# Will this change to a Trainium2 kernel pass its check?

The kernel runs 3 model parts in a row (whispe, codegen350, persimmon) on the 8 cores of one Trainium2 chip. It is written with Tile and Bass and kept as a source tree under src/, which a build step joins into one file. The check builds it, runs it in the instruction-level simulator with the race detector on, and compares the outputs with a reference. The source before the change passes.

## The change

~~~diff
--- a/src/codegen350/flow.py
+++ b/src/codegen350/flow.py
@@ -11,7 +11,7 @@
 from src.persimmon import enter as enter3
 from src.persimmon.merge import Merge
 from src.whispe import finish as finish1
-WEIGHTS = 25.0
+WEIGHTS = 23.5
 def run(kit):
     kit.arena.stage("codegen350.run")
     with Channel(kit, finish1.buffers(kit) + buffers(kit) + enter3.buffers(kit), 4) as channel:
@@ -29,14 +29,14 @@
     span = lambda j: (j * BLOCK, BLOCK)
     keys, first = qkv.Turned(kit, attend.SHAPE, qkv.K, 0, TOKENS), qkv.Turned(kit, attend.SHAPE, qkv.Q, *span(FIRST))
     last, values = qkv.Turned(kit, attend.SHAPE, qkv.Q, *span(LAST)), qkv.Values(kit, attend.SHAPE, qkv.V, 0, TOKENS)
-    out += [gate] + keys.ops(0, turn.puts) + first.ops(1, turn.puts) + values.ops(4, turn.puts) + last.ops(20, turn.puts)
+    out += [gate] + keys.ops(0, turn.puts) + first.ops(1, turn.puts) + values.ops(4, turn.puts) + last.ops(20, turn.puts, 0.3)
     one, zero = attend.block(kit, FIRST), attend.block(kit, LAST)
     ups = [Up(kit, FIRST), Up(kit, LAST)]
     downs = [Down(kit, j, channel) for j in (FIRST, LAST)]
     enter = enter3.Enter(kit, channel)
     out += one.ops(2, [values.last], keys.puts + first.puts)
     out += ups[0].ops(9, 0.0, None, one.exps, turn.puts)
-    out += downs[0].ops(11, 0.0, ups[0].gelus + [one.last])
+    out += downs[0].ops(11, 0.0, ups[0].gelus[:1] + [one.last])
     out += enter.ops(12, downs[0].sent)
     out += zero.ops(20, [values.last], keys.puts + last.puts, ups[0].gelus)
     out += ups[1].ops(24, 0.1, ups[0], zero.exps, ())
--- a/src/codegen350/qkv.py
+++ b/src/codegen350/qkv.py
@@ -3,6 +3,7 @@
 from src.common.planner import ACT, DVE, PE, Op, act, dve, pe
 from src.common.softmax import ROWS
 Q, K, V = range(3)
+PER = 2
 class Projection:
     def __init__(self, kit, shape, i, first, n):
         self.kit, self.shape, self.i, self.n = kit, shape, i, n
@@ -10,13 +11,18 @@
     def weight(self, k):
         at = (self.i * KT + k) * P
         return self.kit.stream.get("codegen350.qkvo")[:, at : at + P]
-    def matmuls(self):
-        self.ps = self.kit.ps("codegen350.scores", self.shape.scores, (P, self.n))
-        for k in range(KT):
+    def matmuls(self, part):
+        if part == 0:
+            self.ps = self.kit.ps("codegen350.scores", self.shape.scores, (P, self.n))
+        for k in range(part * PER, (part + 1) * PER):
             rhs = self.kit.live.h[:, k, self.span]
             self.kit.nc.tensor.matmul(self.ps[:], lhsT=self.weight(k), rhs=rhs, start=k == 0, stop=k == KT - 1)
-    def op(self, rank, needs):
-        return Op(PE, pe(*[self.n] * KT), self.matmuls, list(needs), rank, pool="scores")
+    def parts(self, rank, needs, patience):
+        out = []
+        for part in range(KT // PER):
+            after = out[-1:] + needs[part * PER : (part + 1) * PER]
+            out.append(Op(PE, pe(*[self.n] * PER), lambda part=part: self.matmuls(part), after, rank, patience, None if part else "scores"))
+        return out
 class Turned(Projection):
     def angles(self):
         kit = self.kit
@@ -32,24 +38,26 @@
         (lo, hi), live = ROWS[h], self.kit.live
         out = (live.q if self.i == Q else live.k)[h][lo:hi, self.span]
         (self.kit.nc.vector.tensor_copy if h else self.kit.nc.scalar.copy)(out, self.out[lo:hi, :])
-    def ops(self, rank, needs):
-        mm = self.op(rank, needs)
-        by = Op(DVE, dve(self.n, 2), self.angles, [mm], rank, frees=[mm])
+    def ops(self, rank, needs, patience=0.0):
+        mm = self.parts(rank, needs, patience)
+        by = Op(DVE, dve(self.n, 2), self.angles, mm[-1:], rank, frees=mm[:1])
         add = Op(PE, pe(self.n, self.n), self.add, [by], rank, pool="keys")
         self.puts = [Op(DVE if h else ACT, dve(self.n) if h else act(self.n), lambda h=h: self.put(h), [add], rank, frees=[add]) for h in range(2)]
-        return [mm, by, add] + self.puts
+        return [*mm, by, add] + self.puts
 class Values(Projection):
-    def matmuls(self):
-        self.ps = self.kit.ps("codegen350.scores", self.shape.scores, (P, TILES, 2, HEAD))
-        for t in range(TILES):
-            for k in range(KT):
-                lhs = self.kit.live.h[:, k, t * P : (t + 1) * P]
-                self.kit.nc.tensor.matmul(self.ps[:, t], lhsT=lhs, rhs=self.weight(k), start=k == 0, stop=k == KT - 1)
+    def matmuls(self, t):
+        if t == 0:
+            self.ps = self.kit.ps("codegen350.scores", self.shape.scores, (P, TILES, 2, HEAD))
+        for k in range(KT):
+            lhs = self.kit.live.h[:, k, t * P : (t + 1) * P]
+            self.kit.nc.tensor.matmul(self.ps[:, t], lhsT=lhs, rhs=self.weight(k), start=k == 0, stop=k == KT - 1)
     def put(self):
         out, src = self.kit.live.v[:].rearrange("p t h e -> p (t h) e"), self.ps[:].rearrange("p t h e -> p (t h) e")
         self.kit.nc.vector.tensor_copy(out[:, :, :HEAD], src)
     def ops(self, rank, needs):
-        mm = Op(PE, pe(*[P] * (KT * TILES)), self.matmuls, list(needs), rank, pool="scores")
-        self.last = Op(DVE, dve(TOKENS), self.put, [mm], rank, frees=[mm])
-        return [mm, self.last]
+        mm = []
+        for t in range(TILES):
+            mm.append(Op(PE, pe(*[P] * KT), lambda t=t: self.matmuls(t), mm[-1:] + list(needs), rank, 0.0, None if t else "scores"))
+        self.last = Op(DVE, dve(TOKENS), self.put, mm[-1:], rank, frees=mm[:1])
+        return mm + [self.last]
 
--- a/src/common/norms.py
+++ b/src/common/norms.py
@@ -7,9 +7,13 @@
         self.raw, self.mv = kit.sb(name + ".raw"), kit.sb(name + ".mv")
         self.mean, self.var, self.eps, self.neg, self.rstd, self.shift = (self.mv[lo:hi, i : i + 1] for i in range(6))
     def stats(self, parts):
+        for c, part in enumerate(parts):
+            self.part(c, part)
+        self.whole()
+    def part(self, c, x):
+        self.kit.nc.vector.bn_stats(self.raw[self.lo : self.hi, c, :], x)
+    def whole(self):
         nc, rows = self.kit.nc, slice(self.lo, self.hi)
-        for c, part in enumerate(parts):
-            nc.vector.bn_stats(self.raw[rows, c, :], part)
         nc.vector.bn_aggr(self.mv[rows, 0:2], self.raw[rows])
         nc.vector.tensor_scalar(self.eps, self.var, EPS, None, ALU.add)
     def total(self, x, junk):
--- a/src/persimmon/enter.py
+++ b/src/persimmon/enter.py
@@ -25,13 +25,14 @@
         norm, n = self.norm, self.n
         self.kit.live.sum = {}
         totals = self.totals = [Op(PE, pe(*[COLS] * 3), lambda i=i: finish2.run(self.kit, FIRST, i, RINGS[i]), [got], rank, pool=POOLS[i]) for i in range(2)]
-        stats = Op(DVE, 1.5, lambda: norm.stats([self.part(0), self.part(1)]), totals, rank)
-        root = Op(POOL, 0.75, norm.root, [stats], rank)
+        stats = [Op(DVE, 0.65, lambda i=i: norm.part(i, self.part(i)), [totals[i]], rank) for i in range(2)]
+        stats.append(Op(DVE, 0.35, norm.whole, list(stats), rank))
+        root = Op(POOL, 0.75, norm.root, stats[-1:], rank)
         centers = [Op(DVE, dve(COLS), lambda: norm.center(n[LO:HI, :COLS], self.part(0)), [root], rank)]
         centers.append(Op(ACT, act(COLS), lambda: norm.center_act(n[LO:HI, COLS:], self.part(1)), [root], rank))
         self.sent = Op(NET, net(0.5), self.send, centers, rank)
         keeps = [Op(DVE if i else ACT, dve(COLS) if i else act(COLS), lambda i=i: finish2.keep(self.kit, FIRST, i), centers, rank + 1, frees=[totals[i]]) for i in range(2)]
-        return [*totals, stats, root, *centers, self.sent, *keeps, Op(POOL, 1.1, self.double, keeps, rank + 5)]
+        return [*totals, *stats, root, *centers, self.sent, *keeps, Op(POOL, 1.1, self.double, keeps, rank + 5)]
 def turn(kit):
     nc, live = kit.nc, kit.live
     live.ng = kit.sb("persimmon.h")
--- a/src/persimmon/merge.py
+++ b/src/persimmon/merge.py
@@ -28,8 +28,8 @@
     def ops(self, rank, ready, needs):
         out, tens = [], []
         for k in range(KT):
-            a = Op(ACT, act(HIDDEN), lambda k=k: self.scale(k), [], rank, 0.3, ready=ready + k)
-            out += [a, Op(DVE, 1.35, lambda k=k: self.add(k), [a], rank, 0.3)]
+            a = Op(ACT, act(HIDDEN), lambda k=k: self.scale(k), [], rank, 0.4, ready=ready + k)
+            out += [a, Op(DVE, 1.35, lambda k=k: self.add(k), [a], rank, 0.4)]
         for m in range(HT):
             tens.append(Op(PE, 0.45, lambda m=m: self.products(m), list(needs) + tens[-1:], rank, 0.3, ready=ready + KT))
         return out + tens + [Op(DVE, 0.15, self.bias, list(tens), rank)]
--- a/src/whispe/begin.py
+++ b/src/whispe/begin.py
@@ -26,10 +26,10 @@
     for j in range(BLOCKS):
         block = norm_a.Block(kit, j)
         ops += block.ops(ops[:1])
-        q, k, v = qkv.block(kit, j, block.puts)
-        ops += q + k + v
-        queries.append(q[1:])
-        keys += k[1:]
+        mine, q, k, v = qkv.block(kit, j, block.puts)
+        ops += mine
+        queries.append(q)
+        keys += k
         values += v
         roots = block.roots
     ones = Op(POOL, 1.6, lambda: softmax.ones(kit, kit.nc.gpsimd.memset), list(roots), 25)
--- a/src/whispe/qkv.py
+++ b/src/whispe/qkv.py
@@ -3,18 +3,20 @@
 from src.common.softmax import ROWS
 from src.whispe.attend import SHAPE
 Q, K, V = range(3)
+ORDER = ((0, 4, 1, 5), (2, 6, 3, 7))
 class Projection:
     def __init__(self, kit, i, at, n):
         self.kit, self.i, self.span = kit, i, slice(at, at + n)
         self.t = at // P
-    def matmuls(self):
+    def matmuls(self, parts):
         nc, h, w = self.kit.nc, self.kit.live.h, self.kit.stream.get("whispe.qkv")
         n = self.span.stop - self.span.start
-        self.ps = self.kit.ps("whispe.scores", SHAPE.scores, (P, 2, HEAD) if self.i == V else (P, n))
-        for k in range(KT):
+        if 0 in parts:
+            self.ps = self.kit.ps("whispe.scores", SHAPE.scores, (P, 2, HEAD) if self.i == V else (P, n))
+        for k in (k for part in parts for k in ORDER[part]):
             weight, tokens = w[:, (self.i * KT + k) * P : (self.i * KT + k + 1) * P], h[:, k, self.span]
             lhs, rhs = (tokens, weight) if self.i == V else (weight, tokens)
-            nc.tensor.matmul(self.ps[:], lhsT=lhs, rhs=rhs, start=k == 0, stop=k == KT - 1)
+            nc.tensor.matmul(self.ps[:], lhsT=lhs, rhs=rhs, start=k == ORDER[0][0], stop=k == ORDER[1][-1])
     def put(self, h):
         nc, live, (lo, hi) = self.kit.nc, self.kit.live, ROWS[h]
         dst, bias = (live.q, "whispe_b_q") if self.i == Q else (live.k, "whispe_b_k")
@@ -28,12 +30,17 @@
         self.kit.nc.vector.tensor_tensor(self.kit.live.v[:, self.t, :, :HEAD], self.ps[:], bias, ALU.add)
     def ops(self, needs, rank):
         n = self.span.stop - self.span.start
-        mm = Op(PE, pe(*[n] * KT), self.matmuls, needs, rank, pool="scores")
         if self.i == V:
-            return [mm, Op(DVE, dve(P), self.put_values, [mm], rank, frees=[mm])]
-        return [mm] + [Op(DVE if h else ACT, dve(n) if h else act(n), lambda h=h: self.put(h), [mm], rank, frees=[mm]) for h in range(2)]
+            mm = Op(PE, pe(*[n] * KT), lambda: self.matmuls((0, 1)), needs, rank, pool="scores")
+            self.puts = [Op(DVE, dve(P), self.put_values, [mm], rank, frees=[mm])]
+            return [mm] + self.puts
+        a = Op(PE, pe(*[n] * (KT // 2)), lambda: self.matmuls((0,)), [needs[k] for k in ORDER[0]], rank, pool="scores")
+        b = Op(PE, pe(*[n] * (KT // 2)), lambda: self.matmuls((1,)), [a] + [needs[k] for k in ORDER[1]], rank)
+        self.puts = [Op(DVE if h else ACT, dve(n) if h else act(n), lambda h=h: self.put(h), [b], rank, frees=[a]) for h in range(2)]
+        return [a, b] + self.puts
 def block(kit, j, needs):
-    q, k = (Projection(kit, i, j * BLOCK, BLOCK).ops(needs, 2 * j + 2) for i in (Q, K))
-    v = [op for t in range(BLOCK // P) for op in Projection(kit, V, j * BLOCK + t * P, P).ops(needs, 11)]
-    return q, k, v
+    parts = [Projection(kit, i, j * BLOCK, BLOCK) for i in (Q, K)]
+    parts += [Projection(kit, V, j * BLOCK + t * P, P) for t in range(BLOCK // P)]
+    ops = [op for p in parts for op in p.ops(needs, 11 if p.i == V else 2 * j + 2)]
+    return ops, parts[0].puts, parts[1].puts, [op for p in parts[2:] for op in p.puts]
 
~~~

## Review

The change splits projection matmuls into parts, splits the layer norm statistics, shortens a wait list in flow.py and alters planner patience. What does src/codegen350/flow.py hold around the edited lines, and which objects do the needs lists name?

~~~text
$ cat -n src/codegen350/flow.py | sed -n '1,70p'
1	from src.codegen350 import attend, qkv
2	from src.codegen350.down import Down, buffers
3	from src.codegen350.config import TOKENS
4	from src.codegen350.enter import Turn
5	from src.codegen350.flow_dims import FIRST, LAST
6	from src.codegen350.up import Up
7	from src.common import planner
8	from src.common.dims import BLOCK
9	from src.common.exchange import Channel
10	from src.common.planner import SP, Op
11	from src.persimmon import enter as enter3
12	from src.persimmon.merge import Merge
13	from src.whispe import finish as finish1
14	WEIGHTS = 25.0
15	def run(kit):
16	    kit.arena.stage("codegen350.run")
17	    with Channel(kit, finish1.buffers(kit) + buffers(kit) + enter3.buffers(kit), 4) as channel:
18	        planner.emit(ops(kit, channel), {**attend.SHAPE.pools()})
19	def ops(kit, channel):
20	    live = kit.live
21	    live.hid, live.mix = kit.sb("codegen350.hid"), kit.sb("codegen350.mix")
22	    turn = Turn(kit)
23	    out = turn.ops(0)
24	    def behind():
25	        kit.stream.pump(4, gate=live.gate2)
26	        finish1.send(kit, channel, live.gate2)
27	        finish1.store(kit)
28	    gate = Op(SP, 0.0, behind, out[:1])
29	    span = lambda j: (j * BLOCK, BLOCK)
30	    keys, first = qkv.Turned(kit, attend.SHAPE, qkv.K, 0, TOKENS), qkv.Turned(kit, attend.SHAPE, qkv.Q, *span(FIRST))
31	    last, values = qkv.Turned(kit, attend.SHAPE, qkv.Q, *span(LAST)), qkv.Values(kit, attend.SHAPE, qkv.V, 0, TOKENS)
32	    out += [gate] + keys.ops(0, turn.puts) + first.ops(1, turn.puts) + values.ops(4, turn.puts) + last.ops(20, turn.puts)
33	    one, zero = attend.block(kit, FIRST), attend.block(kit, LAST)
34	    ups = [Up(kit, FIRST), Up(kit, LAST)]
35	    downs = [Down(kit, j, channel) for j in (FIRST, LAST)]
36	    enter = enter3.Enter(kit, channel)
37	    out += one.ops(2, [values.last], keys.puts + first.puts)
38	    out += ups[0].ops(9, 0.0, None, one.exps, turn.puts)
39	    out += downs[0].ops(11, 0.0, ups[0].gelus + [one.last])
40	    out += enter.ops(12, downs[0].sent)
41	    out += zero.ops(20, [values.last], keys.puts + last.puts, ups[0].gelus)
42	    out += ups[1].ops(24, 0.1, ups[0], zero.exps, ())
43	    out += downs[1].ops(26, 0.1, ups[1].gelus + [zero.last])
44	    out.append(Op(SP, 0.0, lambda: kit.stream.pump(4, gate=live.gate3), enter.totals))
45	    out += Merge(kit).ops(18, WEIGHTS, [enter.sent])
46	    return out
~~~

Nothing has been printed yet about the planner that turns Op objects into an instruction order. How does src/common/planner.py treat needs, pool, frees, rank and patience, and does it insert waits itself?

~~~text
$ cat -n src/common/planner.py | sed -n '1,80p'
1	from collections import defaultdict
2	from dataclasses import dataclass, field
3	PE, ACT, DVE, POOL, SP, NET = "PE", "ACT", "DVE", "POOL", "SP", "NET"
4	HOP = 0.08
5	TABLE = 1.3
6	def pe(*columns):
7	    return sum(n / 1950 + 0.01 for n in columns)
8	def act(n, count=1):
9	    return count * (0.2 + n * 0.00083)
10	def dve(n, count=1):
11	    return count * (0.08 + n * 0.00104)
12	def net(megabytes):
13	    return 3.5 + 3 * megabytes
14	@dataclass(eq=False)
15	class Op:
16	    engine: str
17	    cost: float
18	    emit: object
19	    after: list = field(default_factory=list)
20	    rank: float = 0.0
21	    patience: float = 0.0
22	    pool: str = None
23	    frees: list = field(default_factory=list)
24	    ready: float = 0.0
25	def order(ops, pools):
26	    end, busy, takes, freed_by = {}, defaultdict(float), defaultdict(list), {}
27	    for op in ops:
28	        for taker in op.frees:
29	            freed_by[taker] = op
30	    left, out = list(ops), []
31	    def start(op):
32	        if any(a not in end for a in op.after):
33	            return None
34	        at = max([busy[op.engine], op.ready] + [end[a] + (HOP if a.engine != op.engine else 0.0) for a in op.after])
35	        if op.pool and len(takes[op.pool]) >= pools[op.pool]:
36	            last = freed_by[takes[op.pool][-pools[op.pool]]]
37	            if last not in end:
38	                return None
39	            at = max(at, end[last] + HOP)
40	        return at
41	    while left:
42	        starts = [(at + op.patience, op.rank, at, i) for i, op in enumerate(left) if (at := start(op)) is not None]
43	        assert starts, "the stage's work waits for itself"
44	        _, _, at, i = min(starts)
45	        op = left.pop(i)
46	        end[op] = busy[op.engine] = at + op.cost
47	        if op.pool:
48	            takes[op.pool].append(op)
49	        out.append((at, op))
50	    out.sort(key=lambda x: x[0])
51	    return out, max(end.values())
52	def emit(ops, pools):
53	    ordered, length = order(ops, pools)
54	    for _, op in ordered:
55	        op.emit()
56	    print("PLAN", len(ops), round(length, 1), [round(at, 1) for at, op in ordered if op.engine == NET])
57	    return length
~~~

src/common/planner.py lines 25 to 51 sort operations by planned start, and lines 54 and 55 emit them in that order and insert no waits, so the after lists are what hold an operation behind its producers; flow.py line 39 passes all of ups[0].gelus before the change. What does each gelu write in up.py?

~~~text
$ cat -n src/codegen350/up.py | sed -n '1,70p'
1	from src.codegen350.config import HIDDEN, HT
2	from src.common.dims import ACTF, BLOCK, KT, P
3	from src.common.planner import ACT, PE, TABLE, Op, act, pe
4	BANKS = (6, 7)
5	class Up:
6	    def __init__(self, kit, j):
7	        self.kit, self.j, self.ps = kit, j, {}
8	    def matmuls(self, m, part):
9	        kit, b = self.kit, m // 2
10	        w = kit.stream.get("codegen350.up").rearrange("p (k c) -> p k c", c=HIDDEN)
11	        if m % 2 == part == 0:
12	            self.ps[b] = kit.ps("codegen350.up", [BANKS[b]], (P, 2, BLOCK))
13	        for k in range(part * KT // 2, (part + 1) * KT // 2):
14	            rhs = kit.live.h[:, k, self.j * BLOCK : (self.j + 1) * BLOCK]
15	            kit.nc.tensor.matmul(self.ps[b][:, m % 2, :], lhsT=w[:, k, m * P : (m + 1) * P], rhs=rhs, start=k == 0, stop=k == KT - 1)
16	    def gelu(self, m):
17	        out, bias = self.kit.live.hid[:, m, self.j, :], self.kit.vecs.col("codegen350_b_up", m)
18	        self.kit.nc.scalar.activation(out, self.ps[m // 2][:, m % 2, :], ACTF.Gelu_apprx_tanh, bias=bias)
19	    def ops(self, rank, patience, before, exps, needs):
20	        out, self.gelus = [], []
21	        for m in range(HT):
22	            for part in range(2):
23	                after = out[-1:] + list(needs) + (before.gelus[m // 2 * 2 : m // 2 * 2 + 2] if before else [])
24	                out.append(Op(PE, pe(*[BLOCK] * (KT // 2)), lambda m=m, part=part: self.matmuls(m, part), after, rank, patience))
25	        for m, mm in enumerate(out[1::2]):
26	            cost = act(BLOCK) + (TABLE if exps and m == 0 else 0.0)
27	            self.gelus.append(Op(ACT, cost, lambda m=m: self.gelu(m), [mm] + list(exps) + self.gelus[-1:], rank + 1))
28	        return out + self.gelus
~~~

The planner's lines show that an operation without an after entry may be emitted before its producer. What does Down in src/codegen350/down.py do with its needs list, and which slices of the hidden tile does each of its operations read?

~~~text
$ cat -n src/codegen350/down.py | sed -n '1,80p'
1	from src.codegen350.attend import POOLS, RINGS
2	from src.codegen350.config import BLOCKS, HT
3	from src.common.dims import COLS, KT, P, WIDTH
4	from src.common.planner import ACT, DVE, NET, PE, Op, act, dve, net, pe
5	def buffers(kit):
6	    kit.live.got = [kit.sb("codegen350.got") for _ in range(BLOCKS)]
7	    return [t[:] for t in kit.live.got]
8	class Down:
9	    def __init__(self, kit, j, channel):
10	        self.kit, self.j, self.channel, self.ps = kit, j, channel, {}
11	        self.part = kit.sb("codegen350.part")
12	    def matmuls(self, t, n):
13	        kit, live = self.kit, self.kit.live
14	        w_o = kit.stream.get("codegen350.qkvo")[:, 3 * KT * P : 4 * KT * P]
15	        down = kit.stream.get("codegen350.down").rearrange("p (k c) -> p k c", c=WIDTH)
16	        rows, cols = slice(t * P, (t + 1) * P), slice(n * COLS, (n + 1) * COLS)
17	        ps = self.ps[t, n] = kit.ps(*RINGS[n], (P, COLS))
18	        for m in range(HT):
19	            kit.nc.tensor.matmul(ps[:], lhsT=live.hid[:, m, self.j, rows], rhs=down[:, m, cols], start=m == 0, stop=False)
20	        kit.nc.tensor.matmul(ps[:], lhsT=live.mix[:, self.j, rows], rhs=w_o[:, cols], start=False, stop=True)
21	    def put(self, t, n):
22	        out = self.part[:, t, n * COLS : (n + 1) * COLS]
23	        (self.kit.nc.scalar.copy if n else self.kit.nc.vector.tensor_copy)(out, self.ps[t, n][:])
24	    def send(self):
25	        self.channel.swap(self.kit.live.got[self.j][:], self.part[:], "R (S p) t c -> S (R p) t c")
26	    def ops(self, rank, patience, needs):
27	        out, puts = [], []
28	        for t in range(2):
29	            for n in range(WIDTH // COLS):
30	                mm = Op(PE, pe(*[COLS] * (HT + 1)), lambda t=t, n=n: self.matmuls(t, n), list(needs), rank, patience, POOLS[n])
31	                puts.append(Op(ACT if n else DVE, act(COLS) if n else dve(COLS), lambda t=t, n=n: self.put(t, n), [mm], rank, frees=[mm]))
32	                out.append(mm)
33	        self.sent = Op(NET, net(1.0), self.send, list(puts), rank)
34	        return out + puts + [self.sent]
~~~

The flow file passes turn.puts to the projections, and in the Turned ones the changed code slices it two entries at a time. How many puts does Turn in src/codegen350/enter.py create, in which order, and which part of live.h does each write?

~~~text
$ cat -n src/codegen350/enter.py | sed -n '1,80p'
1	from src.codegen350.attend import POOLS, RINGS
2	from src.codegen350.config import ROWS, TILES, TOKENS
3	from src.common.dims import ACTF, ALU, BF16, COLS, HALF, KT, P
4	from src.common.norms import Norm
5	from src.common.planner import ACT, DVE, PE, Op, act, dve, pe
6	from src.whispe import finish as finish1
7	PAIRS = KT // 2
8	def buffers(kit):
9	    kit.live.rows2 = kit.sb("codegen350.all")
10	    return [kit.live.rows2[:]]
11	def run(kit, channel):
12	    live = kit.live
13	    parts = [ps[:ROWS, :] for ps in live.down]
14	    norm, n = Norm(kit, "codegen350.ln", 0, ROWS), kit.sb("codegen350.n")
15	    norm.stats(parts)
16	    norm.root()
17	    norm.center(n[:, :COLS], parts[0])
18	    norm.center_act(n[:, COLS:], parts[1])
19	    channel.gather(live.rows2[:], n[:], "R (b i) c -> S (R i) b c", i=HALF)
20	    finish1.run(kit)
21	class Turn:
22	    def __init__(self, kit):
23	        self.kit, self.ps = kit, {}
24	        self.h = kit.live.h = kit.sb("codegen350.h")
25	    def flip(self, b):
26	        kit = self.kit
27	        self.ps[b] = kit.ps(*RINGS[b % 2], (P, 2, TOKENS), dtype=BF16)
28	        for k in (2 * b, 2 * b + 1):
29	            for t in range(TILES):
30	                mm = kit.nc.tensor.transpose(self.ps[b][:, k % 2, t * P : (t + 1) * P], kit.live.rows2[:, t, k * P : (k + 1) * P], kit.consts.eye)
31	                if k == t == 0:
32	                    kit.live.gate2 = mm
33	    def put(self, k):
34	        nc, src, vec = self.kit.nc, self.ps[k // 2][:, k % 2, :], self.kit.vecs
35	        g, b = vec.col("codegen350_g_a", k), vec.col("codegen350_b_a", k)
36	        if k % 2:
37	            nc.scalar.activation(self.h[:, k, :], src, ACTF.Identity, bias=b, scale=g)
38	        else:
39	            nc.vector.tensor_scalar(self.h[:, k, :], src, g, b, ALU.mult, ALU.add)
40	    def ops(self, rank):
41	        out, self.puts = [], []
42	        for b in range(PAIRS):
43	            flip = Op(PE, pe(*[P] * (2 * TILES)), lambda b=b: self.flip(b), [], rank, pool=POOLS[b % 2])
44	            out.append(flip)
45	            for k in (2 * b, 2 * b + 1):
46	                cost = act(TOKENS) if k % 2 else dve(TOKENS)
47	                self.puts.append(Op(ACT if k % 2 else DVE, cost, lambda k=k: self.put(k), [flip], rank, frees=[flip]))
48	        return out + self.puts
~~~

Turn.puts is ordered by k (enter.py lines 42 to 47), so the part slices match; Down line 19 reads every hid slice m while flow line 39 would now order it after gelus[:1]. What do src/codegen350/attend.py's neighbours define?

~~~text
$ grep -rnE '^(class|def|from|import|[A-Z_]+ ?=)|exps|\.last' src/codegen350
src/codegen350/down.py:1:from src.codegen350.attend import POOLS, RINGS
src/codegen350/down.py:2:from src.codegen350.config import BLOCKS, HT
src/codegen350/down.py:3:from src.common.dims import COLS, KT, P, WIDTH
src/codegen350/down.py:4:from src.common.planner import ACT, DVE, NET, PE, Op, act, dve, net, pe
src/codegen350/down.py:5:def buffers(kit):
src/codegen350/down.py:8:class Down:
src/codegen350/angles.py:1:from src.codegen350.config import TILES, TOKENS
src/codegen350/angles.py:2:from src.common.consts import ROT
src/codegen350/angles.py:3:from src.common.dims import ACTF, BF16, P
src/codegen350/angles.py:4:N = ROT // 2
src/codegen350/angles.py:5:def load(kit, queue):
src/codegen350/angles.py:9:def run(kit, banks):
src/codegen350/config.py:1:from src.common.dims import AXES, BLOCK, OWN, P
src/codegen350/config.py:2:from src.common.stream import Load
src/codegen350/config.py:3:TOKENS = 512
src/codegen350/config.py:4:BLOCKS = TOKENS // BLOCK
src/codegen350/config.py:5:ROWS = BLOCKS * OWN
src/codegen350/config.py:6:TILES = TOKENS // P
src/codegen350/config.py:7:HIDDEN = 512
src/codegen350/config.py:8:HT = HIDDEN // P
src/codegen350/config.py:9:SCALE = 0.125
src/codegen350/config.py:10:SPEC = {f"codegen350_w_{x}": (None, AXES) for x in ("q", "k", "v", "up")} | {f"codegen350_w_{x}": (AXES, None) for x in ("o", "down")}
src/codegen350/config.py:12:COLUMNS = [f"codegen350_{x}" for x in ("g_a", "b_a", "b_up")]
src/codegen350/config.py:13:def loads(ins):
src/codegen350/flow.py:1:from src.codegen350 import attend, qkv
src/codegen350/flow.py:2:from src.codegen350.down import Down, buffers
src/codegen350/flow.py:3:from src.codegen350.config import TOKENS
src/codegen350/flow.py:4:from src.codegen350.enter import Turn
src/codegen350/flow.py:5:from src.codegen350.flow_dims import FIRST, LAST
src/codegen350/flow.py:6:from src.codegen350.up import Up
src/codegen350/flow.py:7:from src.common import planner
src/codegen350/flow.py:8:from src.common.dims import BLOCK
src/codegen350/flow.py:9:from src.common.exchange import Channel
src/codegen350/flow.py:10:from src.common.planner import SP, Op
src/codegen350/flow.py:11:from src.persimmon import enter as enter3
src/codegen350/flow.py:12:from src.persimmon.merge import Merge
src/codegen350/flow.py:13:from src.whispe import finish as finish1
src/codegen350/flow.py:14:WEIGHTS = 25.0
src/codegen350/flow.py:15:def run(kit):
src/codegen350/flow.py:19:def ops(kit, channel):
(95 lines in all)
~~~

The down needs list combines the first gelu with one.last, and one comes from attend.block. Which operation is one.last in src/codegen350/attend.py, and how many score and key banks does SHAPE give the pools?

~~~text
$ cat -n src/codegen350/attend.py | sed -n '1,70p'
1	from src.codegen350.config import SCALE, TOKENS
2	from src.common import heads
3	SHAPE = heads.Shape("codegen350", TOKENS, True, SCALE, scores=(0, 1), keys=(2, 3), mixed=4, row=5)
4	RINGS = (("codegen350.scores", SHAPE.scores), ("codegen350.keys", SHAPE.keys))
5	POOLS = ("scores", "keys")
6	def block(kit, j):
7	    def put(j, turned):
8	        kit.nc.scalar.copy(kit.live.mix[:, j, :], turned[:].rearrange("p t q -> p (t q)"))
9	    return heads.Block(kit, SHAPE, j, put=put)
~~~

Names such as HT, KT, TILES and COLS decide how many operations are planned, and they rest on dims values that no printed line gives yet. What values do the dims files assign?

~~~text
$ grep -rnE '^[A-Z_, 0-9]+ = ' src
src/schedule.py:10:ENGINES = {mybir.EngineType.SP, mybir.EngineType.PE, mybir.EngineType.Activation, mybir.EngineType.DVE, mybir.EngineType.Pool}
src/schedule.py:11:STAGES = plan.STAGES + plan2.STAGES + plan3.STAGES
src/schedule.py:12:FIRST, LAST = STAGES[0], STAGES[-1]
src/schedule.py:13:SHARED = [
src/common/arena.py:4:LIMIT = 207 * 1024
src/common/dims.py:2:P = 128
src/common/dims.py:3:CORES = 8
src/common/dims.py:4:GROUPS = [list(range(CORES))]
src/common/dims.py:5:BLOCK = 256
src/common/dims.py:6:HALF = P // CORES
src/common/dims.py:7:OWN = 2 * HALF
src/common/dims.py:8:WIDTH = 1024
src/common/dims.py:9:KT = WIDTH // P
src/common/dims.py:10:HEAD = 64
src/common/dims.py:11:COLS = 512
src/common/dims.py:12:BANK = 2048
src/common/dims.py:13:EPS = 1e-05
src/common/dims.py:14:BF16 = mybir.dt.bfloat16
src/common/dims.py:15:F32 = mybir.dt.float32
src/common/dims.py:16:ACTF = mybir.ActivationFunctionType
src/common/dims.py:17:ALU = mybir.AluOpType
src/common/dims.py:18:AXES = ("core_a", "core_b", "hbm")
src/common/stream.py:5:SLOT = 4096
src/common/stream.py:6:SLOTS = 16
src/common/stream.py:7:SEMS = 12
src/common/stream.py:8:TICKS = 16
src/common/order.py:2:_SYNC = mybir.DependencyInfo(mybir.DependencyClass.Sync, mybir.DependencyReason.DATA)
src/common/order.py:3:_ORDER = mybir.DependencyInfo(mybir.DependencyClass.NoSync, mybir.DependencyReason.DATA)
src/common/consts.py:4:MASKED = -(2.0**100)
src/common/consts.py:5:ROT = 32
src/common/consts.py:31:PARTS = {"eye": lambda: np.eye(P, dtype=np.float32), "pick3": lambda: _pick(3 * OWN), "pick2": lambda: _pick(2 * OWN)}
src/common/consts.py:33:WIDTHS = {"eye": P, "pick3": 3 * OWN, "pick2": 2 * OWN, "turn": P, "mask": P, "spread": P, "fold": 2 * OWN}
src/common/consts.py:34:REST = {n: w for n, w in WIDTHS.items() if n != "eye"}
src/common/consts.py:35:WIDE = sum(REST.values())
src/common/softmax.py:3:ROWS = ((0, HEAD), (HEAD, P))
src/common/softmax.py:4:EXTRA = (HEAD, 0)
src/common/heads.py:5:PITCH = HEAD + 2
src/common/heads.py:6:STEPS = BLOCK // P
src/common/planner.py:3:PE, ACT, DVE, POOL, SP, NET = "PE", "ACT", "DVE", "POOL", "SP", "NET"
src/common/planner.py:4:HOP = 0.08
(114 lines in all)
~~~

HT is 512 // 128 = 4 and KT is 1024 // 128 = 8 from config.py lines 7 to 8 and dims.py lines 2 to 9, but Block lies in src/common/heads.py. Which operation is Block.last, and what does it wait on?

~~~text
$ cat -n src/common/heads.py | sed -n '1,80p'
1	from dataclasses import dataclass
2	from src.common.dims import ALU, BF16, BLOCK, COLS, HEAD, P
3	from src.common.planner import ACT, DVE, NET, PE, TABLE, Op, act, dve, pe
4	from src.common.softmax import EXTRA, divide, exp, max_to_row, row_max
5	PITCH = HEAD + 2
6	STEPS = BLOCK // P
7	@dataclass(frozen=True)
8	class Shape:
9	    name: str
10	    tokens: int
11	    causal: bool
12	    scale: float
13	    scores: tuple
14	    keys: tuple
15	    mixed: int
16	    row: int
17	    def seen(self, t):
18	        return (t + 1) * P if self.causal else self.tokens
19	    def chunks(self, j):
20	        n = [self.seen(STEPS * j + i) for i in range(STEPS)]
21	        out = [[(i, 0, min(COLS, n[i]))] for i in range(STEPS)]
22	        rest = [(i, COLS, n[i] - COLS) for i in range(STEPS) if n[i] > COLS]
23	        return out + ([rest] if rest else [])
24	    def pools(self):
25	        return {"scores": len(self.scores), "keys": len(self.keys), "row": 1, "mixed": 1}
26	class Unit:
27	    def __init__(self, kit, a, j, h):
28	        self.kit, self.a, self.j, self.h = kit, a, j, h
29	        self.neg, self.ps, self.tiles = kit.sb(a.name + ".neg"), {}, {}
30	        self.chunks = a.chunks(j)
31	        split = len(self.chunks) > STEPS
32	        self.part = [kit.sb(a.name + ".max") for _ in range(2)] if split else [self.neg]
33	        self.pairs = a.seen(STEPS * j + 1) // (2 * P)
34	    def score(self, c):
35	        kit, a, nc, live = self.kit, self.a, self.kit.nc, self.kit.live
36	        ps = self.ps[c] = kit.ps(a.name + ".scores", a.scores, (P, COLS))
37	        for at, (i, first, n) in enumerate(self.chunks[c]):
38	            t = STEPS * self.j + i
39	            out, lhs = ps[:, at * n : (at + 1) * n], live.q[self.h][:, t * P : (t + 1) * P]
40	            nc.tensor.matmul(out, lhsT=lhs, rhs=live.k[self.h][:, first : first + n], start=True, stop=not a.causal, skip_group_check=True)
41	            if a.causal:
42	                nc.tensor.matmul(out[:, n - P :], lhsT=kit.consts.eye, rhs=kit.consts.mask, start=False, stop=True, skip_group_check=True)
43	    def max(self, c):
44	        i, _, n = self.chunks[c][0]
45	        m = len(self.chunks[c])
46	        row_max(self.kit, self.part[c // STEPS][:, i : i + m], self.ps[c][:, : m * n].rearrange("p (m n) -> p m n", m=m))
47	    def combine(self):
48	        self.kit.nc.vector.tensor_tensor(self.neg[:], self.part[0][:], self.part[1][:], ALU.min)
49	    def row(self):
50	        at = EXTRA[self.h]
51	        self.ps["row"] = self.kit.ps(self.a.name + ".row", [self.a.row], (P, BLOCK))
52	        for i in range(STEPS):
53	            max_to_row(self.kit, self.ps["row"][at : at + 1, i * P : (i + 1) * P], self.neg[:, i : i + 1], self.kit.consts.eye)
54	    def copy(self):
55	        at, j = EXTRA[self.h], self.j
56	        self.kit.nc.scalar.copy(self.kit.live.q[self.h][at : at + 1, j * BLOCK : (j + 1) * BLOCK], self.ps["row"][at : at + 1, :])
57	    def keys(self, pair):
58	        kit, a, j, nc, live = self.kit, self.a, self.j, self.kit.nc, self.kit.live
59	        ps = self.ps["keys", pair] = kit.ps(a.name + ".keys", a.keys, (P, 2, BLOCK))
60	        edge = a.causal and pair == j
61	        for i in range(2):
62	            t, c = 2 * pair + i, i * P if edge else 0
63	            rhs = live.q[self.h][:, j * BLOCK + c : (j + 1) * BLOCK]
64	            nc.tensor.matmul(ps[:, i, c:], lhsT=live.k[self.h][:, t * P : (t + 1) * P], rhs=rhs, start=True, stop=not edge, skip_group_check=True)
65	            if edge:
66	                nc.tensor.matmul(ps[:, i, c : c + P], lhsT=kit.consts.mask, rhs=kit.consts.eye, start=False, stop=True, skip_group_check=True)
67	    def exp(self, pair):
68	        kit, a, ps = self.kit, self.a, self.ps["keys", pair]
69	        p = self.tiles[pair] = kit.sb(a.name + ".p")
70	        if a.causal and pair == self.j:
71	            for i in range(2):
72	                exp(kit, p[:, i, i * P :], ps[:, i, i * P :], a.scale)
73	        else:
74	            exp(kit, p[:], ps[:], a.scale)
75	    def sums(self, block):
76	        a, h = self.a, self.h
77	        for i in range(STEPS):
78	            n = a.seen(STEPS * self.j + i) // P
79	            for t in range(n):
80	                lhs, rhs = self.tiles[t // 2][:, t % 2, i * P : (i + 1) * P], self.kit.live.v[:, t, h, : HEAD + 1]
~~~

The first 80 lines of src/common/heads.py show scores, row, keys and exp but stop inside sums. How do the operations of Block depend on each other, and what is last?

~~~text
$ cat -n src/common/heads.py | sed -n '80,159p'
80	                lhs, rhs = self.tiles[t // 2][:, t % 2, i * P : (i + 1) * P], self.kit.live.v[:, t, h, : HEAD + 1]
81	                self.kit.nc.tensor.matmul(block.mixed[:, i, h, : HEAD + 1], lhsT=lhs, rhs=rhs, start=t == 0, stop=t == n - 1)
82	    def ops(self, rank, needs):
83	        cols = [sum(n for _, _, n in c) for c in self.chunks]
84	        score = [Op(PE, pe(n), lambda c=c: self.score(c), list(needs), rank, pool="scores") for c, n in enumerate(cols)]
85	        top = [Op(DVE, dve(n), lambda c=c: self.max(c), [score[c]], rank, frees=[score[c]]) for c, n in enumerate(cols)]
86	        if len(self.part) > 1:
87	            top.append(Op(DVE, 0.15, self.combine, list(top), rank))
88	        row = Op(PE, pe(P, P), self.row, list(top), rank, pool="row")
89	        copy = Op(ACT, act(BLOCK), self.copy, [row], rank, frees=[row])
90	        keys = [Op(PE, pe(BLOCK, BLOCK), lambda p=p: self.keys(p), [copy], rank, pool="keys") for p in range(self.pairs)]
91	        ex = [Op(ACT, act(2 * BLOCK), lambda p=p: self.exp(p), [keys[p]], rank, frees=[keys[p]]) for p in range(self.pairs)]
92	        return score + top + [row, copy] + keys + ex, ex
93	class Block:
94	    def __init__(self, kit, a, j, send=None, put=None):
95	        self.kit, self.a, self.j, self.send, self.put = kit, a, j, send, put
96	        self.units = [Unit(kit, a, j, h) for h in range(2)]
97	    def open(self):
98	        self.mixed, self.rows = self.kit.ps(self.a.name + ".mixed", [self.a.mixed], (P, STEPS, 2, PITCH)), self.kit.sb(self.a.name + ".rows")
99	        self.units[0].sums(self)
100	    def divide(self):
101	        groups = lambda ap: ap.rearrange("p i h e -> p (i h) e")
102	        mixed = self.mixed[:]
103	        out = self.rows[:].rearrange("p i (h e) -> p (i h) e", h=2)
104	        divide(self.kit, out, groups(mixed[:, :, :, :HEAD]), groups(mixed[:, :, :, HEAD : HEAD + 1]), self.kit.sb(self.a.name + ".rec"))
105	    def turn(self):
106	        self.turned = self.kit.ps(self.a.name + ".keys", self.a.keys, (P, STEPS, P), dtype=BF16)
107	        for i in range(STEPS):
108	            self.kit.nc.tensor.transpose(self.turned[:, i, :], self.rows[:, i, :], self.kit.consts.eye)
109	    def ops(self, rank, values=(), queries=(), table=()):
110	        out, sums = [], []
111	        self.exps = []
112	        for h, u in enumerate(self.units):
113	            mine, ex = u.ops(rank + h, queries)
114	            if table and h == 0:
115	                ex[0].cost += TABLE
116	            for op in ex:
117	                op.after += list(table)
118	            self.exps += ex
119	            n = sum(self.a.seen(STEPS * self.j + i) // P for i in range(STEPS))
120	            first = [sums[0]] if h else []
121	            sums.append(Op(PE, n * 0.035, (lambda: self.units[1].sums(self)) if h else self.open, ex + list(values) + first, rank + h, pool=None if h else "mixed"))
122	            out += mine + [sums[-1]]
123	        div = Op(DVE, 0.6, self.divide, list(sums), rank + 1, frees=[sums[0]])
124	        if self.send:
125	            self.last = Op(NET, 0.0, lambda: self.send(self.j, self.rows), [div], rank + 1)
126	            return out + [div, self.last]
127	        turn = Op(PE, pe(P, P), self.turn, [div], rank + 1, pool="keys")
128	        self.last = Op(ACT, act(BLOCK), lambda: self.put(self.j, self.turned), [turn], rank + 1, frees=[turn])
129	        return out + [div, turn, self.last]
~~~

No printed line shows whether a read with no earlier writer is refused at build or left to the simulator. Which lines of lib/concourse mention uninitialised or unwritten reads?

~~~text
$ grep -rnE 'uninit|unwritten|never written|no writer|before.*written|stale read|not been written|read of released|after release' lib/concourse
(library or docs, not printed)
~~~

lib/concourse/bass_interp_rust.pyi line 462 says unwritten or foreign bytes raise by default. flow.py line 39 and down.py line 19 leave gelus 1 to 3 unordered before Down; the value of FIRST, which sets block one, was not printed. What does src/codegen350/flow_dims.py assign?

~~~text
$ cat -n src/codegen350/flow_dims.py | sed -n '1,20p'
1	FIRST, LAST = 1, 0
~~~

flow_dims.py line 1 gives FIRST 1, LAST 0, so block one is the first block. Does the changed kernel read hid slices 2 and 3 before their gelus?

## Verdict

1. flow.py line 39 would hand Down only gelus[:1] and one.last, while down.py line 19 reads hid slices m 0 to 3. Before, all four gelus stood in the list; planner.py lines 52 to 55 emit by planned start, so that list fixed program order.
2. ACT after the last exp, ending at E: gelu0 costs 0.4125 + 1.3 = 1.7125 (planner.py line 9, up.py line 26). one.last (heads.py lines 121 to 128) is ready at E + 0.08 + 0.245 + 0.08 + 0.6 + 0.08 + 0.151 + 0.08 = E + 1.316. At E + 1.7125 its rank 3 beats gelu1's rank 10; it ends at E + 2.125. gelu1, gelu2, gelu3 start at E + 2.125, 2.5375, 2.95. Down may start at E + 2.205, before gelu2 and gelu3. A hand plan found PE free then.
3. Tile then likely sees a later overwrite, not a producer: Down reads unwritten slices 2 and 3, and the simulator's check raises.
4. Projection parts in codegen350: enter.py lines 42 to 47 list puts by k; start and stop match the order. This point is closed.
5. Statistics parts: each follows its own total, whole follows both. Closed, apart from norms.py, seen only in the change.

Forecast: bad read.

## The check

~~~text
tile_stack_whispe_codegen350_persimmon.py: 45 modules, 1537 lines
E   concourse.bass_interp.WorkerFailure: Worker process crashed during simulation: 1 (exit code 1), 2 (exit code 1), 3 (exit code 1), 4 (exit code 1), 5 (exit code 1), 6 (exit code 1), 7 (exit code 1), 8 (exit code 1)
E   Worker 1 raised RuntimeError: Attempt to read data for sbuf tensor codegen350_hid_0_1475 (id: 152) accessed memory that's potentially conflicting with
E     - whispe_n_5_297 (debug: Some(OpDebugInfo(OpDebugInfoData { op_name: None, tensorizer_id: None, filename: Some("tile_stack_whispe_codegen350_persimmon.py"), lineno: Some(78), bass_funcname: Some("common_arena__Arena.take"), kernel_name: Some("test_tile_stack_whispe_codegen350_persimmon:timed_kernel"), 
E    [len(self.mem_ids) = 216]
E   caused by RuntimeError: in instruction I-3855: OpDebugInfo(OpDebugInfoData { op_name: None, tensorizer_id: None, filename: Some("tile_stack_whispe_codegen350_persimmon.py"), lineno: Some(420), bass_funcname: Some("codegen350_down__Down.matmuls"), kernel_name: Some("test_tile_stack_whispe_codegen350_persimmon:timed_kernel"), 
E   (The other workers' errors are in this exception's `raised`, and on stderr.)
1 failed
~~~

## Finding the cause

The simulator raised at Down.matmuls on a read of codegen350_hid whose bytes were last written through whispe_n. up.py line 27 chains each gelu behind the one before it. Is waiting for the last gelu enough for the kernel to pass?

The message names instruction I-3855, issued by Down.matmuls, reading codegen350_hid where bytes were last written through whispe_n_5. src/codegen350/down.py line 19 reads hid[:, m, j] for all four m. The change cut the wait list at src/codegen350/flow.py line 39 from ups[0].gelus to ups[0].gelus[:1]. src/common/planner.py lines 31 to 51 place an operation once the entries of its after list have ended, and lines 54 and 55 emit in that order. By the plan worked by hand, one.last follows gelu 0 on ACT and Down starts before gelus 2 and 3, so Tile likely saw no writer of slices 2 and 3 to wait for. up.py line 27 puts each gelu behind the previous one, so the last gelu stands for all four.

~~~diff
--- a/src/codegen350/flow.py
+++ b/src/codegen350/flow.py
@@ -36,7 +36,7 @@
     enter = enter3.Enter(kit, channel)
     out += one.ops(2, [values.last], keys.puts + first.puts)
     out += ups[0].ops(9, 0.0, None, one.exps, turn.puts)
-    out += downs[0].ops(11, 0.0, ups[0].gelus[:1] + [one.last])
+    out += downs[0].ops(11, 0.0, ups[0].gelus[-1:] + [one.last])
     out += enter.ops(12, downs[0].sent)
     out += zero.ops(20, [values.last], keys.puts + last.puts, ups[0].gelus)
     out += ups[1].ops(24, 0.1, ups[0], zero.exps, ())
~~~

The kernel likely builds and passes, because Down is then planned after the last gelu, and that gelu follows the other three in up.py line 27. The split projections, statistics and Merge timing stay as changed.

~~~text
tile_stack_whispe_codegen350_persimmon.py: 45 modules, 1537 lines
Relative error of output 0 in the simulator: 3.339e-03
Relative error of output 1 in the simulator: 4.811e-03
Relative error of output 2 in the simulator: 5.610e-03
1 passed
~~~

## Why

In src/codegen350/flow.py line 39 the change cut the gelus in the wait list of downs[0] from all four to ups[0].gelus[:1], while src/codegen350/down.py line 19 reads all four m slices of hid. src/common/planner.py emits operations by planned start, so this list no longer held Down behind gelus 1 to 3. The failed run stopped in Down.matmuls at a read of codegen350_hid, on bytes potentially conflicting with whispe_n_5. Replacing [:1] by [-1:] was the patch's one edit, and that run passed; this ties the failure to that list. The message does not name the slices; that they were 2 and 3 rests on the hand plan. Here, the list whose only gelu was the first failed, and lists containing the last gelu, which up.py line 27 chains behind the others, held.

Read before the verdict: src/codegen350/flow.py:1-70, src/common/planner.py:1-80, src/codegen350/up.py:1-70, src/codegen350/down.py:1-80, src/codegen350/enter.py:1-80, src/codegen350/attend.py:1-70, src/common/heads.py:1-80, src/common/heads.py:80-159, src/codegen350/flow_dims.py:1-20.
